# Will this change to a Trainium2 kernel pass its check?

The kernel runs 3 model parts in a row (siglip, confl, internlm) on the 8 cores of one Trainium2 chip. It is written with Tile and Bass and kept as a source tree under src/, which a build step joins into one file. The check builds it, runs it in the instruction-level simulator with the race detector on, and compares the outputs with a reference. The source before the change passes.

## The change

~~~diff
--- a/src/common/exchange.py
+++ b/src/common/exchange.py
@@ -58,6 +58,17 @@
     def grant_pieces(self, recv):
         for i, piece in enumerate(recv):
             self.grant(f"recv{i}", piece)
+    def mark(self, order=range(1, 8)):
+        sems = {r: self._sem() for r in range(1, 8)}
+        for arm in self.tc.SwitchCoreId([mybir.EngineType.Pool], n=128):
+            r = arm.logical % 8
+            if r:
+                to = get_cc_xor_peer_info(arm.logical, r, node_id_4=arm.node_id_4)
+                one = to.peer_dma_mask & -to.peer_dma_mask
+                self.cc.remote_sem_update(sems[r], pid=to.peer_pid, routing_id=to.peer_routing_id, dma_engine_mask=one, release=[])
+            else:
+                for s in order:
+                    self.cc.wait_inc(sems[s], 1, block_collective=True)
     def claim(self, name):
         if name in self.credits:
             self.cc.wait_inc(*self.credits.pop(name), block_collective=True)
--- a/src/confl/ffn.py
+++ b/src/confl/ffn.py
@@ -14,6 +14,8 @@
     nc, s = e.nc, e.cf
     norm.center(e, x, xm, K, W, 1, s.h, s.sq[:, :, 0:W], [1, 2], {"x": src, "sq": s.sq}, AF.Silu, 5)
     arrived = e.X.centred(s.hall, s.rall, s.h, e.c.rs[:, 0:W])
+    if n == 'f1':
+        e.X.mark((7, 6, 5, 4, 3, 2, 1))
     nc.gpsimd.tensor_scalar(s.xb[:], norm.spread(vec(s, f"b_{n}down"), W), 0.5, None, op0=OP.mult)
     nc.gpsimd.tensor_tensor(s.xb[:], s.xb[:], x, OP.add)
     return arrived
--- a/src/main.py
+++ b/src/main.py
@@ -10,7 +10,7 @@
 from src.siglip.config import SHARDS as SG_SHARDS
 from src.siglip.plan import ARRIVALS as SG_ARRIVALS, PLAN as SG_PLAN
 ALL = ("core_a", "core_b", "hbm")
-TRANSFERS = 40
+TRANSFERS = 61
 class Env:
     def __init__(self, tc, ins, outs):
         self.tc, self.nc, self.ins, self.outs = tc, tc.nc, ins, outs
--- a/src/schedule.py
+++ b/src/schedule.py
@@ -61,6 +61,7 @@
     cache.load_keys(e, range(9, 12))
     cf_qkv.qkv(e)
     arrived = cf_attn.attention(e)
+    e.X.mark((7, 6, 5, 4, 3, 2, 1))
     cf_proj.window(e)
     conv.bias(e)
     sg_ffn.turned(e)
--- a/src/siglip/attn.py
+++ b/src/siglip/attn.py
@@ -48,4 +48,5 @@
     }
     attn.attention(e, q, k, s.v, s.P, s.PT, s.top[:, 0:8], s.top[:, 8:16], send, DH, 0, windows, fill, tensors, (3, 7))
     e.X.scatter(s.mixr[:], s.mixs[:])
+    e.X.mark((7, 6, 5, 4, 3, 2, 1))
 
~~~

## Review

The diff adds a method mark to src/common/exchange.py, called in three places, and raises TRANSFERS from 40 to 61. This read is to find out how exchange.py allocates semaphores, sends updates and waits on them in the methods around the new one.

~~~text
$ cat -n src/common/exchange.py | sed -n '1,80p'
1	from concourse import mybir
2	from concourse.replica_groups import get_cc_xor_peer_info
3	class Exchange:
4	    def __init__(self, tc, cc):
5	        self.tc, self.cc, self.used, self.credits = tc, cc, 0, {}
6	    def _sem(self):
7	        self.used += 1
8	        return self.cc.sems[self.used - 1]
9	    def gather(self, every, mine, hold=False):
10	        self.sent(every, mine)(hold)
11	    def sent(self, every, mine):
12	        sem = self._sem()
13	        inc = self.cc.remote_dma_broadcast_einops(every, mine, remote_sem=sem, repeat="R p f -> S p R f")
14	        return lambda hold=False: self.cc.wait_inc(sem, inc, acquire=[every], block_collective=hold)
15	    def scatter(self, recv, send):
16	        self.scattered(recv, send)()
17	    def scattered(self, recv, send):
18	        sem = self._sem()
19	        inc = self.cc.remote_dma_broadcast_einops(
20	            recv.rearrange("p r f -> p (r f)"), send.rearrange("p s f -> p (s f)"), remote_sem=sem, rearrange="R p (S f) -> S p (R f)", sizes={"S": 8}
21	        )
22	        return lambda hold=False: self.cc.wait_inc(sem, inc, acquire=[recv], block_collective=hold)
23	    def to_first(self, *parts):
24	        sems = [self._sem() for _ in parts]
25	        for arm in self.tc.SwitchCoreId([mybir.EngineType.Pool], n=128):
26	            r = arm.logical % 8
27	            for sem, (every, mine) in zip(sems, parts):
28	                to = {s: get_cc_xor_peer_info(arm.logical - r + s, s, node_id_4=arm.node_id_4) for s in every}
29	                if r in to:
30	                    self.cc.remote_dma(
31	                        every[r], mine, remote_sem=sem, pid=to[r].peer_pid, routing_id=to[r].peer_routing_id, dma_engine_mask=to[r].peer_dma_mask
32	                    )
33	                if r == 0:
34	                    self.cc.wait_inc(sem, sum(t.peer_dma_mask.bit_count() for t in to.values()), acquire=list(every.values()))
35	    def neighbours(self, recv, send):
36	        sem = self._sem()
37	        for arm in self.tc.SwitchCoreId([mybir.EngineType.Pool], n=128):
38	            r, came = arm.logical % 8, 0
39	            for side, peer in enumerate((r - 1, r + 1)):
40	                if peer in range(8):
41	                    to, back = (get_cc_xor_peer_info(arm.logical - r + s, r ^ peer, node_id_4=arm.node_id_4) for s in (r, peer))
42	                    self.cc.remote_dma(
43	                        recv[:, 1 - side, :], send[:, side, :], remote_sem=sem, pid=to.peer_pid, routing_id=to.peer_routing_id, dma_engine_mask=to.peer_dma_mask
44	                    )
45	                    came += back.peer_dma_mask.bit_count()
46	                else:
47	                    self.tc.nc.gpsimd.memset(recv[:, side, :], 0.0)
48	            self.cc.wait_inc(sem, came, acquire=[recv])
49	    def on_first(self, queue, body):
50	        engines = {"sync": [mybir.EngineType.SP], "scalar": [mybir.EngineType.Activation, mybir.EngineType.SP]}[queue]
51	        for arm in self.tc.SwitchCoreId(engines, n=128):
52	            if arm.logical % 8 == 0:
53	                body()
54	    def grant(self, name, *buffers):
55	        sem = self._sem()
56	        signal = self.cc.remote_sem_update_broadcast(sem, release=[b[:] for b in buffers])
57	        self.credits[name] = (sem, signal.ins.remote_sem_inc())
58	    def grant_pieces(self, recv):
59	        for i, piece in enumerate(recv):
60	            self.grant(f"recv{i}", piece)
61	    def claim(self, name):
62	        if name in self.credits:
63	            self.cc.wait_inc(*self.credits.pop(name), block_collective=True)
64	    def centred(self, halls, rall, h, rs):
65	        self.claim("hall")
66	        for every, mine in zip(halls, h):
67	            self.gather(every[:], mine[:].rearrange("p k t -> p (k t)"))
68	        return self.sent(rall[:], rs)
~~~

The lines show that these exchanges take their slots in turn from cc.sems and that broadcasts take an increment from the library. This search is to find where the library defines remote_sem_update, wait_inc, block_collective and the semaphore pool.

~~~text
$ grep -rnE 'remote_sem_update|def wait_inc|block_collective|remote_sem_inc|class .*Collective|num_sems|n_sems' lib/concourse
(library or docs, not printed)
~~~

The search did not show the pool's definition, but it pointed to lib/concourse/open_sends.py line 656, a message about blocking waits for sends. This read is to find out what that check refuses and how it counts sends inside a per-core switch.

~~~text
$ cat -n lib/concourse/open_sends.py | sed -n '600,679p'
(library or docs, not printed)
~~~

This search is to find where src/ sets TRANSFERS, takes semaphores, grants, claims, and issues every exchange, so that the count of semaphores and the order of sends can be followed.

~~~text
$ grep -rnE 'TRANSFERS|e\.X\b|\.X\.|Exchange\(|cc\.|TileCollectiveContext|turned\(|ffn\.(start|open|rise|up|centre|norm)|\.claim|\.grant|on_first' src
src/main.py:13:TRANSFERS = 40
src/main.py:35:        with tc.collective(replica_groups=[list(range(8))], shared_outs=e.arrivals(), sems=TRANSFERS) as cc:
src/main.py:36:            e.X = Exchange(tc, cc)
src/main.py:38:            assert e.X.used == TRANSFERS, e.X.used
src/schedule.py:34:    sg_ffn.up(e)
src/schedule.py:42:    cf_ffn.norm_first(e)
src/schedule.py:66:    sg_ffn.turned(e)
src/schedule.py:81:    arrived = cf_ffn.norm_second(e)
src/schedule.py:110:    cf_out.turned(e)
src/internlm/attn.py:92:    e.X.gather(s.mall[:], s.mixT[:])
src/internlm/out.py:16:    e.X.on_first("scalar", lambda: e.nc.scalar.dma_start(out=e.outs[1][384:512, :], in_=e.il.rowsz[:]))
src/internlm/out.py:28:    e.X.to_first(proj.gathered(e.y[1], e.cf.yn[:]), ({r: s.yall[:, r, :] for r in range(1, 8)}, s.yall[:, 0, :]))
src/internlm/out.py:30:    e.X.on_first("sync", lambda: e.nc.sync.dma_start(out=e.outs[2][:, :], in_=e.il.yall[:].rearrange("p r f -> p (r f)")))
src/common/proj.py:73:    e.X.on_first(queue, body)
src/common/proj.py:76:    e.X.on_first(queue, lambda: getattr(e.nc, queue).dma_start(out=out[64:n, :], in_=y[64:n, :]))
src/common/ffn.py:29:    e.X.grant("hall", *halls, rs)
src/common/ffn.py:63:        e.X.claim(f"recv{i}")
src/common/ffn.py:64:        e.X.scatter(recv[i][:], piece[:])
src/common/exchange.py:8:        return self.cc.sems[self.used - 1]
src/common/exchange.py:13:        inc = self.cc.remote_dma_broadcast_einops(every, mine, remote_sem=sem, repeat="R p f -> S p R f")
src/common/exchange.py:14:        return lambda hold=False: self.cc.wait_inc(sem, inc, acquire=[every], block_collective=hold)
src/common/exchange.py:19:        inc = self.cc.remote_dma_broadcast_einops(
src/common/exchange.py:22:        return lambda hold=False: self.cc.wait_inc(sem, inc, acquire=[recv], block_collective=hold)
src/common/exchange.py:30:                    self.cc.remote_dma(
src/common/exchange.py:34:                    self.cc.wait_inc(sem, sum(t.peer_dma_mask.bit_count() for t in to.values()), acquire=list(every.values()))
src/common/exchange.py:42:                    self.cc.remote_dma(
src/common/exchange.py:48:            self.cc.wait_inc(sem, came, acquire=[recv])
src/common/exchange.py:49:    def on_first(self, queue, body):
src/common/exchange.py:56:        signal = self.cc.remote_sem_update_broadcast(sem, release=[b[:] for b in buffers])
src/common/exchange.py:60:            self.grant(f"recv{i}", piece)
src/common/exchange.py:63:            self.cc.wait_inc(*self.credits.pop(name), block_collective=True)
src/common/exchange.py:65:        self.claim("hall")
src/confl/last.py:72:    e.X.scatter(s.recvz[:], s.sendz[:])
src/confl/last.py:101:        self.e.X.claim(f"recv{self.i}")
src/confl/last.py:102:        self.e.X.scatter(self.e.cf.recv[self.i][:], self.e.cf.send[self.i][:])
src/confl/last.py:163:    e.X.gather(s.zall[:], s.yz[:].rearrange("p m t -> p (m t)"), hold=True)
src/confl/attn.py:35:    return e.X.scattered(s.mixr[:], s.mixs[:])
src/confl/ffn.py:16:    arrived = e.X.centred(s.hall, s.rall, s.h, e.c.rs[:, 0:W])
src/confl/ffn.py:39:    e.X.grant_pieces(s.recv)
src/confl/ffn.py:40:    e.X.scatter(s.recvx[:], s.xs[:])
(49 lines in all)
~~~

In open_sends.py the read lines refuse a ring reset unless GpSimd has, on all paths, waited for each earlier send with its own local_sem, and list as a reset point of Bacc the first send within or behind a branch or loop that sends; src/ passes TRANSFERS as sems at src/main.py line 35. This search is to find the Tile methods behind cc: wait_inc, the remote calls and SwitchCoreId.

~~~text
$ grep -rnE 'def (wait_inc|remote_\w+|collective|_?SwitchCoreId|switch_core_id|_monotonic\w*|remote_sem_inc|get_cc_xor_peer_info|_send\w*|_checking_signals)\b|class (SwitchCoreId|TileCollectiveContext|_?SwitchCore\w*)|block_collective' lib/concourse/tile.py
(library or docs, not printed)
~~~

In lib/concourse/tile.py TileCollectiveContext begins near line 603, wait_inc at 727 and the sem updates at 1217. This read is to find out how the class records waits and sends, which waits run on Pool, and what ring or slot rules it states.

~~~text
$ cat -n lib/concourse/tile.py | sed -n '735,814p'
(library or docs, not printed)
~~~

This read is to find out what remote_sem_update does with release and which tokens it uses.

~~~text
$ cat -n lib/concourse/tile.py | sed -n '1215,1290p'
(library or docs, not printed)
~~~

The wait with block_collective executes on Pool and holds this collective's later sends, and remote_sem_update follows the same issue-order token. What slots or rings demand of many sends was not shown. This read is to find what the class says of slots, rings and semaphore counts.

~~~text
$ cat -n lib/concourse/tile.py | sed -n '603,682p'
(library or docs, not printed)
~~~

This read is to find where the mark falls in src/schedule.py and where the arrivals there are waited for.

~~~text
$ cat -n src/schedule.py | sed -n '22,101p'
22	    cf_load.weights_ffn1(e, "down")
23	    cache.load_keys(e, range(0, 4))
24	    cf_load.rows_more(e)
25	    il_load.rows(e)
26	    sg_proj.project(e)
27	    sg_ffn.left(e)
28	    cf_load.taps(e)
29	    cf_load.diagonals(e, range(0, 2))
30	    e.stream.sent(e.sg.h0, e.sg.h1)
31	    cf_load.weights_qkv(e)
32	    cache.load_values(e, range(0, 1))
33	    cache.load_keys(e, range(4, 8))
34	    sg_ffn.up(e)
35	    sg_ffn.down(e)
36	    cf_load.vectors(e)
37	    il_load.vectors(e)
38	    cf_ffn.prepare(e, "f1", e.cf.f1up, 5)
39	    cf_load.rotary(e)
40	    sg_ffn.total(e)
41	def confl(e):
42	    cf_ffn.norm_first(e)
43	    cf_load.diagonals(e, range(2, 5))
44	    cache.turn_keys(e, range(0, 4), by_act=True, fill=2)
45	    e.stream.sent(e.cf.h0, e.cf.h1, e.c.rs)
46	    cf_load.weights_out(e)
47	    il_load.angles(e)
48	    cache.load_keys(e, range(8, 9))
49	    cf_ffn.first(e)
50	    cf_qkv.prepare(e)
51	    cache.turn_keys(e, range(4, 7), by_act=True)
52	    cf_ffn.total(e)
53	    cf_qkv.normed(e)
54	    cf_qkv.halo(e)
55	    cache.turn_keys(e, range(7, 9), by_act=True, fill=5)
56	    cf_load.diagonals(e, range(5, 8))
57	    e.stream.sent(e.cf.h0, e.cf.h1)
58	    cf_load.weights_pw1(e, 0)
59	    cf_load.weights_pw1(e, 1)
60	    cf_load.weights_pw2(e, 1)
61	    cache.load_keys(e, range(9, 12))
62	    cf_qkv.qkv(e)
63	    arrived = cf_attn.attention(e)
64	    cf_proj.window(e)
65	    conv.bias(e)
66	    sg_ffn.turned(e)
67	    cache.turn_keys(e, (9, 10, 11))
68	    arrived()
69	    cf_qkv.release(e)
70	    sg_ffn.send(e)
71	    cf_proj.project(e)
72	    e.stream.sent(e.cf.mixs)
73	    sg_ffn.store_own(e)
74	    cf_load.weights_pw2(e, 0)
75	    cache.load_keys(e, range(12, 16))
76	    cf_load.weights_ffn2(e)
77	    conv.gate(e)
78	    il_load.weights_qkv(e)
79	    conv.taps(e)
80	    conv.finish(e)
81	    arrived = cf_ffn.norm_second(e)
82	    cache.turn_keys(e, (13, 12, 15, 14))
83	    il_qkv.merge(e, range(6))
84	    il_qkv.products(e, (6, 7))
85	    arrived(hold=True)
86	    cf_ffn.residuals(e)
87	    e.stream.came(e.cf.rall)
88	    sg_ffn.store(e)
89	    keep_warm(e, 5, 1)
90	    last.ahead(e)
91	    last.ahead_down(e)
92	    il_qkv.merge_rest(e, (6, 7))
93	    e.stream.sent(e.cf.sendz)
94	    cache.load_values(e, range(2, 3))
95	    last.others(e)
96	    last.norm_ahead(e)
97	    e.stream.sent(e.cf.yz)
98	    cache.load_values(e, range(1, 2))
99	    e.stream.sent(e.cf.send1)
100	    cache.load_values(e, range(3, 4))
101	    il_load.weights_out(e, 0)
~~~

The class text says a send without local_sem gets one of Tile's DMA-complete semaphores, tc.SwitchCoreId adds no ring reset (a tc.If that sends inside an arm still does), and slots come from the TileContext's ring; the diff puts the mark between attention (src/schedule.py line 63) and its arrived call (line 68). This search is to find how large that ring may be against 61.

~~~text
$ grep -rnE 'NUM_COLLECTIVE|COLLECTIVE_SEM|MAX_[A-Z_]*SEM|collective_sem[a-z_]*\b.*=|len\(sems\)|sems (<|>)|semaphores? (ring|left|available)|ring of|too many|more than .*sem|n_collective|_collective_ring' lib/concourse/tile.py
(library or docs, not printed)
~~~

This search is to find in src/ each use of the f1 name, which decides how often the ffn mark is traced.

~~~text
$ grep -rnE 'manual_dep|add_dep|priority|critical|tc\.If|SwitchCoreId|"f1"|'"'"'f1'"'"'|centred\(|start\(e|collective|TileContext|sems|\.order|wait_ge' src
src/main.py:35:        with tc.collective(replica_groups=[list(range(8))], shared_outs=e.arrivals(), sems=TRANSFERS) as cc:
src/schedule.py:2:from src.common.order import keep_warm
src/schedule.py:38:    cf_ffn.prepare(e, "f1", e.cf.f1up, 5)
src/internlm/attn.py:2:from src.common.order import aps, banks, counts, table
src/internlm/attn.py:13:        nc.vector.wait_ge(dv.sem, dv(op))
src/internlm/attn.py:14:    with e.tc.tile_critical(done=done):
src/internlm/attn.py:17:        nc.vector.wait_ge(pe.sem, pe(op))
src/internlm/attn.py:18:        nc.tensor.wait_ge(dv.sem, dv(nc.vector.tensor_copy(s.st[:], ps)))
src/internlm/attn.py:21:        nc.vector.wait_ge(pe.sem, pe(op))
src/internlm/attn.py:30:        nc.scalar.wait_ge(dv.sem, maximum)
src/internlm/attn.py:33:        nc.scalar.wait_ge(dv.sem, below)
src/internlm/attn.py:38:        nc.vector.wait_ge(ac.sem, powers)
src/internlm/attn.py:62:    with e.tc.tile_critical(done=done):
src/internlm/attn.py:72:            engine.wait_ge(pe.sem, pe(op))
src/internlm/attn.py:76:            nc.tensor.wait_ge(count.sem, count.n)
src/internlm/attn.py:84:        nc.scalar.wait_ge(pe.sem, pe(part(28, 32)))
src/internlm/cache.py:1:from src.common.order import aps, banks, busy, sems
src/internlm/cache.py:9:    pe, dv, ac = sems(e, "pe", "dv", "ac")
src/internlm/cache.py:17:        with e.tc.tile_critical(done=done):
src/internlm/cache.py:27:                nc.scalar.wait_ge(pe, 1)
src/internlm/cache.py:30:                nc.vector.wait_ge(pe, 1)
src/internlm/qkv.py:2:from src.common.order import aps, banks, counts, sems, table
src/internlm/qkv.py:6:    dv, ac = sems(e, "dv", "ac")
src/internlm/qkv.py:9:    with e.tc.tile_critical(done=done):
src/internlm/qkv.py:13:                nc.scalar.wait_ge(dv, i - 1)
src/internlm/qkv.py:15:            nc.vector.wait_ge(ac, i + 1)
src/internlm/qkv.py:30:    with e.tc.tile_critical(done=done):
src/internlm/qkv.py:36:        nc.scalar.wait_ge(dv.sem, there[3])
src/internlm/qkv.py:38:        nc.vector.wait_ge(dv.sem, there[7])
src/internlm/qkv.py:45:            nc.tensor.wait_ge(dv.sem, there[k])
src/internlm/qkv.py:48:            nc.tensor.wait_ge(*at)
src/internlm/qkv.py:52:        nc.tensor.wait_ge(dv.sem, there[7])
src/internlm/qkv.py:55:        nc.scalar.wait_ge(pe.sem, summed)
src/internlm/qkv.py:56:        nc.vector.wait_ge(ac.sem, ac(nc.scalar.activation(rs, A.f32(2, 1), AF.Sqrt, bias=c.eps[:, 0:1], scale=1.0 / 1024)))
src/internlm/qkv.py:59:        nc.scalar.wait_ge(dv.sem, root)
src/internlm/qkv.py:60:        nc.scalar.wait_ge(pe.sem, made_v)
src/internlm/qkv.py:65:        nc.vector.wait_ge(dv.sem, root)
src/internlm/qkv.py:66:        nc.vector.wait_ge(pe.sem, made)
src/internlm/qkv.py:72:        nc.vector.wait_ge(dv.sem, n)
src/internlm/qkv.py:76:        nc.tensor.wait_ge(dv.sem, turned)
(234 lines in all)
~~~

Lines in lib/concourse/tile.py named NUM_COLLECTIVE_SEM_LANES as the ring's bound, without its value, and said it grows on demand; the search in src/ was cut before src/confl/ffn.py, so the callers stay unshown. This search is to find the bound's value.

~~~text
$ grep -rnE 'NUM_COLLECTIVE_SEM_LANES|MAX_HOSTGEN_SEM_COUNT|def _monotonic_sems_fit|(no|out of|not enough|fewer than|run out of) .{0,30}semaphores|NUM_SEMAPHORES|num_semaphores' lib/concourse
(library or docs, not printed)
~~~

The last search found the lane bound only as a Rust constant without a value, so whether 61 slots fit is still open. The lines of src/confl/ffn.py outside the diff were likewise not opened. The question for the check is whether the three marks build and end on all 8 cores.

## Verdict

1. The change adds three marks. In each, the arms with r from 1 to 7 send one signal to the peer at XOR distance r, and the arm with r = 0 waits on Pool for each. TRANSFERS goes from 40 to 61, which is 40 + 3 x 7, and src/main.py line 38 asserts equality. That the f1 mark is traced once is likely, not read.
2. Semaphore race: exchange.py _sem gives every r its own slot. One mask bit is sent, so one increment of 1 likely meets one wait for 1. No second sender was seen.
3. Deadlock: with block_collective, wait_inc executes on Pool of core 0, and what the same collective sends, signals or awaits after it stays unissued there until the slot has its count. The token keeps the collective's transfers and wait markers in program order on the Pool queue, so a peer's signal precedes what core 0 sends later, and core 0's earlier sends are already issued. The order 7 to 1 changes nothing, since all seven waits must pass. The Pool order against other engines' slots was not fully read.
4. Ring reset: the class text in lib/concourse/tile.py says tc.SwitchCoreId adds no reset (a tc.If that sends inside an arm would, and mark has none), and these signals name no local_sem, so open_sends.py has nothing to refuse.
5. Memory: release is empty and no buffer is acquired, so no tile loses a wait; arrivals keep their own waits (exchange.py lines 14 and 22).
6. The heaviest open risk is the semaphore count: NUM_COLLECTIVE_SEM_LANES had no printed value. 61 likely fits, so the kernel likely passes.

Forecast: passes.

## The check

~~~text
tile_stack_siglip_confl_internlm.py: 37 modules, 2142 lines
Relative error of output 0 in the simulator: 3.686e-03
Relative error of output 1 in the simulator: 5.297e-03
Relative error of output 2 in the simulator: 6.355e-03
1 passed
~~~

## What the pass rests on

The check passed, so the three marks build with 61 slots and end on all cores. Each r has its own slot, which likely carries the change's safety. This search is to find how the race detector decides a SemaphoreRace when several senders raise one semaphore.

~~~text
$ grep -rnE 'SemaphoreRace|semaphore race|SemRace' lib/concourse
(library or docs, not printed)
~~~

The search gave names in race_detector.pyi line 42 and no rule. This search is to find whether docs state in words what makes several increments of one semaphore racy.

~~~text
$ grep -rnE '[Ss]emaphore.*(race|ambig|order|increment)|(race|ambig).*semaphore|increments.*(order|any|differ)' docs
(library or docs, not printed)
~~~

This read is to find what the stub of the race detector says of a semaphore wait and its remote increments.

~~~text
$ cat -n lib/concourse/race_detector.pyi | sed -n '30,109p'
(library or docs, not printed)
~~~

The lines read in the stub of the race detector gave the exception's name and no rule for a wait that increments of several senders can meet, so that rule stays open here. This patch is to find whether one shared slot for the seven senders of each mark makes the waits of core 0 fail.

In src/common/exchange.py, mark gives each sender r its own slot sems[r], so the wait on sems[s] can be met by the increment of that sender. The patch still takes seven slots, which keeps the count at 61, but lets every sender raise the first one. Core 0 then waits seven times by 1 on a slot that seven unordered increments reach, and each wait before the last can be met by different senders. The race detector should likely stop the run on core 0 in the first mark.

~~~diff
--- a/src/common/exchange.py
+++ b/src/common/exchange.py
@@ -59,7 +59,7 @@
         for i, piece in enumerate(recv):
             self.grant(f"recv{i}", piece)
     def mark(self, order=range(1, 8)):
-        sems = {r: self._sem() for r in range(1, 8)}
+        sems = dict.fromkeys(range(1, 8), [self._sem() for r in range(1, 8)][0])
         for arm in self.tc.SwitchCoreId([mybir.EngineType.Pool], n=128):
             r = arm.logical % 8
             if r:
~~~

Semaphore race: the build likely succeeds, and the race detector should raise SemaphoreRace on worker 1 at a wait of core 0 in a mark, because different increments can meet that wait.

~~~text
tile_stack_siglip_confl_internlm.py: 37 modules, 2142 lines
E   concourse.bass_interp.WorkerRaceCondition: Worker process crashed during simulation: 1 (exit code 1)
E   Worker 1 raised bass_rust.SemaphoreRace: Pool (I-963) waits for semaphore $138 collective_1_88 >= 1, which can be met by core 6 (I-955) (incremented it to 1) and also by core 7 (I-956) (incremented it to 2): on hardware the wait may pass after either.
1 failed
~~~

## Why

In src/common/exchange.py, mark takes a separate slot from _sem for each r from 1 to 7. The arm with that r raises sems[r] on the core at XOR distance r, core 0, which waits on Pool for 1 on each slot. This version passed. With each mark's senders sharing its first slot and the seven waits of 1 kept, the run raised SemaphoreRace on worker 1: Pool's wait on $138 for >= 1 could be met by core 6 or core 7. The runs do not isolate the order 7 to 1, the marks' placement or the bound on slots.

In these runs, waits of 1 on a slot per sender held and successive waits of 1 on a shared slot failed, while to_first and neighbours, in the versions that passed, announce a shared slot's sum in one wait_inc.

Read before the verdict: src/common/exchange.py:1-80, lib/concourse/open_sends.py:600-679, lib/concourse/tile.py:735-814, lib/concourse/tile.py:1215-1290, lib/concourse/tile.py:603-682, src/schedule.py:22-101.
